# Will this change to a Trainium2 kernel pass its check?

The kernel runs 4 model parts in a row (aimv2, gmlpb, mamba370, rnnt) on the 8 cores of one Trainium2 chip. It is written with Tile and Bass and kept as a source tree under src/, which a build step joins into one file. The check builds it, runs it in the instruction-level simulator with the race detector on, and compares the outputs with a reference. The source before the change passes.

## The change

~~~diff
--- a/src/common/consts.py
+++ b/src/common/consts.py
@@ -12,6 +12,7 @@
     "scrap": (CONST + 5184, [128, 1], F32),
     "causalf": (CONST + 5504, [128, 128], F32),
     "onef": (CONST + 6016, [128, 1], F32),
+    "heads": (CONST + 6048, [12, 4], BF16),
 }
 def _fill(k, name, value):
     k.nc.gpsimd.memset(k[name][:], value)
@@ -33,6 +34,10 @@
     return _diagonals(k, "ident", 1.0)
 def rest(k):
     _fill(k, "onef", 1.0)
+    t, g = k["heads"][:], k.nc.gpsimd
+    k.pool.hold(g, k.pool(g.memset(t, 0.0)))
+    for shift in (0, -4, -8):
+        k.pool.hold(g, k.pool(g.affine_select(out=t, in_=t, compare_op=ALU.not_equal, fill=1.0, base=shift, pattern=[[-1, 4]], channel_multiplier=1)))
     _diagonals(k, "identf", 1.0)
     _diagonals(k, "fold", 1.0, 64)
     _diagonals(k, "fold4", 0.25, 32)
--- a/src/common/lanes.py
+++ b/src/common/lanes.py
@@ -18,8 +18,6 @@
     def __init__(self, items):
         self.items, self.turn = list(items), -1
         self.credit = [None] * len(self.items)
-    def restart(self):
-        self.credit = [None] * len(self.items)
     def take(self, *engines):
         self.turn += 1
         credit = self.credit[self.turn % len(self.items)]
@@ -27,6 +25,6 @@
             for engine in engines:
                 lane.hold(engine, count)
         return self.items[self.turn % len(self.items)]
-    def give(self, *credit, back=0):
-        self.credit[(self.turn - back) % len(self.items)] = credit
+    def give(self, *credit):
+        self.credit[self.turn % len(self.items)] = credit
 
--- a/src/gmlpb/dense_out.py
+++ b/src/gmlpb/dense_out.py
@@ -27,7 +27,7 @@
         finished(k, "y1", (dve, c))
         warm(k, k.bank[4], 8)
         finished(k, "send4", (dve, norm_in(k, c, k.bank[6])))
+        tap_diagonals(k)
         for _ in down_first(k, 1, k.bank[4], 22):
             pass
-        tap_diagonals(k)
 
--- a/src/mamba370/mix.py
+++ b/src/mamba370/mix.py
@@ -1,15 +1,14 @@
 from src.common.dims import A, AB, ACT, ALU, CORES, STEPS
-from src.common.lanes import Ring
 from src.mamba370.config import BEHIND, HEAD
 class Mix:
     def __init__(self, k, banks, sums):
-        self.k, self.ring, (self.rows, self.columns) = k, Ring(banks), sums
+        self.k, self.banks, (self.rows, self.columns) = k, banks, sums
         self.scaled, self.read, self.exp, self.joined = {}, {}, {}, {}
     def spread(self, h):
         k, nc = self.k, self.k.nc
-        bank = self.ring.take(nc.tensor)
-        k.act.hold(nc.tensor, self.rows)
-        c = k.pe(nc.tensor.matmul(bank[:], k["identf"][0:4, h:h + 1].to_broadcast([4, 128]), k["run"][:], start=True, stop=True))
+        bank = self.banks[h % 2]
+        k.act.hold(nc.tensor, self.exp[h - 2][1] if h > 1 else self.rows)
+        c = k.pe(nc.tensor.matmul(bank[:], k["heads"][:, h:h + 1].to_broadcast([12, 128]), k["run3"][:], start=True, stop=True))
         self.scaled[h] = (bank, c)
     def fade(self, h):
         k, nc, rc, i = self.k, self.k.nc, self.k["runc"], h % 2
@@ -28,7 +27,6 @@
         for a, (lo, cols) in enumerate(BEHIND):
             last = nc.scalar.activation(k[f"fdo{i}"][:, lo:lo + cols], bank[:, 128 * a + 128:512], ACT.Exp, bias=rc[:, a, h:h + 1])
         self.exp[h] = (diag, k.act(last))
-        self.ring.give((k.act, self.exp[h][1]))
     def join(self, h):
         k, nc, i = self.k, self.k.nc, h % 2
         k.act.hold(nc.vector, self.exp[h][1])
--- a/src/mamba370/plan.py
+++ b/src/mamba370/plan.py
@@ -14,7 +14,8 @@
     "u": (W + 28672, [128, 4, T], BF16),
     "zs": (W + 9728, [128, 2, T], BF16),
     **{n: (EXTRA + 64 * i, [128, 4, 4], F32) for i, n in enumerate(("xb", "ab", "da", "runp"))},
-    "run": (W + 47872, [4, T], F32),
+    "parts": (EXTRA + 256, [128, 4, 12], BF16),
+    "run3": (W + 47872, [12, T], BF16),
     "th0": (W + 49920, [128, T], BF16),
     "th1": (W + 50944, [128, T], BF16),
     "runc": (W + 51968, [128, 4, 4], F32),
--- a/src/mamba370/sequence.py
+++ b/src/mamba370/sequence.py
@@ -32,6 +32,7 @@
         p.conv(1)
         k.dve.hold(nc.tensor, mix.columns)
         p.gate(0, k.bank[7])
+        mix.spread(2)
         mix.fade(1)
         mix.join(0)
         k.dve.hold(nc.tensor, got)
@@ -39,11 +40,10 @@
         vd = link.values(k, p.u[1], k.bank[1])
         mix.acc = k.bank[3:5]
         mix.product(0, vd)
-        mix.spread(2)
         mix.fade(2)
+        mix.spread(3)
         mix.join(1)
         mix.product(1, vd)
-        mix.spread(3)
         mix.fade(3)
         p.gate(1, k.bank[2])
         k.stream.release("wf", k.pe, k.pe.n)
--- a/src/mamba370/steps.py
+++ b/src/mamba370/steps.py
@@ -1,4 +1,4 @@
-from src.common.dims import ACT, ALU
+from src.common.dims import ACT, ALU, BF16
 from src.mamba370.config import DT, T
 def wide(t):
     return t.unsqueeze(1).to_broadcast([128, 4, 4])
@@ -24,17 +24,25 @@
     return dve(nc.vector.scalar_tensor_tensor(da[:], dt[:], -1.0, wide(k["hf"][:]), ALU.mult, ALU.mult))
 def running_sum(k, ready, bank, row_bank):
     nc, pe, act, dve = k.nc, k.pe, k.act, k.dve
-    da, runp = k["da"][:].rearrange("p r h -> p (r h)"), k["runp"]
+    da, runp, parts = k["da"][:].rearrange("p r h -> p (r h)"), k["runp"], k["parts"]
     dve.hold(nc.tensor, ready)
     nc.tensor.matmul(bank[:, 16:32], k["causalf"][:], da, start=True, stop=False, skip_group_check=True)
     for r in (3, 2, 1):
         last = nc.tensor.matmul(bank[:, 32 - 4 * r:32], k["onef"][:].to_broadcast([128, 128]), da[:, 0:4 * r], start=False, stop=r == 1, skip_group_check=True)
     pe.hold(nc.vector, pe(last))
-    c = dve(nc.vector.tensor_copy(runp[:], bank[:, 16:32].rearrange("p (r h) -> p r h", r=4)))
+    total = bank[:, 16:32].rearrange("p (r h) -> p r h", r=4)
+    dve(nc.vector.tensor_copy(parts[:, :, 0:4], total))
+    dve.hold(nc.vector)
+    dve(nc.vector.tensor_tensor(runp[:], total, parts[:, :, 0:4], ALU.subtract))
+    dve.hold(nc.vector)
+    dve(nc.vector.tensor_copy(parts[:, :, 4:8], runp[:]))
+    dve.hold(nc.vector)
+    c = dve(nc.vector.tensor_tensor(parts[:, :, 8:12], runp[:], parts[:, :, 4:8], ALU.subtract))
     dve.hold(nc.tensor, c)
+    rows = row_bank[:].bitcast(BF16)
     for r in range(4):
-        last = nc.tensor.transpose(row_bank[0:4, 128 * r:128 * r + 128], runp[:, r, :], k["identf"][:])
+        last = nc.tensor.transpose(rows[0:12, 128 * r:128 * r + 128], parts[:, r, :], k["ident"][:])
     pe.hold(nc.scalar, pe(last))
-    rows = act(nc.scalar.copy(k["run"][:], row_bank[0:4, 0:T]))
-    return rows, dve(nc.vector.tensor_scalar(k["runc"][:], bank[:, 16:32].rearrange("p (r h) -> p r h", r=4), -1.0, None, ALU.mult))
+    copied = act(nc.scalar.copy(k["run3"][:], rows[0:12, 0:T]))
+    return copied, dve(nc.vector.tensor_scalar(k["runc"][:], total, -1.0, None, ALU.mult))
 
--- a/src/schedule.py
+++ b/src/schedule.py
@@ -35,10 +35,9 @@
     exchange.send(k, (k["recv3"][:], k["send3"][:], "R f S q t -> S f R q t"))
     dense_out(k)
     exchange.send(k, (k["recv4"][:], k["send4"][:], "R p q l -> S p R q l"))
-    y1, = outputs.gather(k, ("y1_all", k["y1"][:]))
     sequence(k)
     exchange.send(k, (k["recv5"][:], k["send5"][:], "R p S f l -> S p R f l"))
-    first, rest = outputs.gather(k, ("y0_first", k["y0_0"][:]), ("y0_rest", k["y0_1"][:]))
+    y1, first, rest = outputs.gather(k, ("y1_all", k["y1"][:]), ("y0_first", k["y0_0"][:]), ("y0_rest", k["y0_1"][:]))
     last(k)
     outputs.store(k, outs[1], y1, ABC)
     y2, = outputs.gather(k, ("y2_all", k["y2"][:]))
~~~

## Review

The change adds the constant heads, the tiles parts and run3, and removes Ring from mix.py. What offsets and sizes do the constants have, and which rows lie near CONST + 6048?

~~~text
$ cat -n src/common/consts.py | sed -n '1,43p'
1	from src.common.arena import CONST
2	from src.common.dims import ALU, BF16, F32, SEQ, STEPS
3	PLAN = {
4	    "ident": (CONST, [128, 128], BF16),
5	    "ones": (CONST + 256, [128, 128], BF16),
6	    "causal": (CONST + 512, [128, 128], BF16),
7	    "identf": (CONST + 768, [128, 128], F32),
8	    "sel": (CONST + 1280, [128, STEPS, 32], BF16),
9	    "eps": (CONST + 2944, [128, 1], F32),
10	    "fold": (CONST + 2976, [128, 128], F32),
11	    "fold4": (CONST + 4672, [128, 128], F32),
12	    "scrap": (CONST + 5184, [128, 1], F32),
13	    "causalf": (CONST + 5504, [128, 128], F32),
14	    "onef": (CONST + 6016, [128, 1], F32),
15	}
16	def _fill(k, name, value):
17	    k.nc.gpsimd.memset(k[name][:], value)
18	def _diagonals(k, name, fill, step=128):
19	    t, g = k[name][:], k.nc.gpsimd
20	    c = k.pool(g.memset(t, 0.0))
21	    k.pool.hold(g, c)
22	    for shift in range(step - 128, 128, step):
23	        c = k.pool(g.affine_select(out=t, in_=t, compare_op=ALU.not_equal, fill=fill, base=shift, pattern=[[-1, 128]], channel_multiplier=1))
24	        k.pool.hold(g, c)
25	    return c
26	def _causal(k, name):
27	    t, g = k[name][:], k.nc.gpsimd
28	    k.pool.hold(g, k.pool(g.memset(t, 1.0)))
29	    k.pool(g.affine_select(out=t, in_=t, compare_op=ALU.is_ge, fill=0.0, base=0, pattern=[[1, 128]], channel_multiplier=-1))
30	def first(k):
31	    _fill(k, "eps", 1e-5)
32	    _fill(k, "ones", 1.0)
33	    return _diagonals(k, "ident", 1.0)
34	def rest(k):
35	    _fill(k, "onef", 1.0)
36	    _diagonals(k, "identf", 1.0)
37	    _diagonals(k, "fold", 1.0, 64)
38	    _diagonals(k, "fold4", 0.25, 32)
39	    _causal(k, "causal")
40	    _causal(k, "causalf")
41	    t, g = k["sel"], k.nc.gpsimd
42	    k.pool.hold(g, k.pool(g.memset(t[:], 0.0)))
43	    k.pool(g.affine_select(out=t[:, :, 0:SEQ], in_=t[:, :, 0:SEQ], compare_op=ALU.not_equal, fill=1.0, base=0, pattern=[[-SEQ, STEPS], [-1, SEQ]], channel_multiplier=1))
~~~

The change also edits src/mamba370/plan.py, the mamba memory table. What offsets and sizes stand there for the tiles near EXTRA + 256 and W + 47872?

~~~text
$ cat -n src/mamba370/plan.py | sed -n '1,38p'
1	from src.common.arena import EXTRA, RECV
2	from src.common.arena import WORK as W
3	from src.common.dims import AB, BF16, CORES, F32
4	from src.mamba370.config import DIM, T
5	PLAN = {
6	    "dtap": (W + 41728, [128, 16, 128], BF16),
7	    "hn": (W + 16896, [AB, 512], BF16),
8	    "mjunk": (W + 17920, [AB, 512], BF16),
9	    "send4": (W + 18944, [128, 4, AB], BF16),
10	    "mstats": (W + 64896, [128, 8], F32),
11	    "recv4": (RECV + 8704, [128, CORES, 4, AB], BF16),
12	    "mhT": (W + 20448, [128, 4, T], BF16),
13	    "pre": (W + 24544, [128, 4, 516], BF16),
14	    "u": (W + 28672, [128, 4, T], BF16),
15	    "zs": (W + 9728, [128, 2, T], BF16),
16	    **{n: (EXTRA + 64 * i, [128, 4, 4], F32) for i, n in enumerate(("xb", "ab", "da", "runp"))},
17	    "run": (W + 47872, [4, T], F32),
18	    "th0": (W + 49920, [128, T], BF16),
19	    "th1": (W + 50944, [128, T], BF16),
20	    "runc": (W + 51968, [128, 4, 4], F32),
21	    "dtc": (W + 52032, [128, 4, 4], F32),
22	    "vd": (W + 52096, [128, 4, 4, 64], BF16),
23	    "gtd": (W + 54144, [128, 4, 128], BF16),
24	    "gto": (W + 55168, [128, 768], BF16),
25	    "fdd0": (W + 56704, [128, 4, 128], BF16),
26	    "fdo0": (W + 57728, [128, 768], BF16),
27	    "fdo1": (W + 16896, [128, 768], BF16),
28	    "fdd1": (W + 18432, [128, 4, 128], BF16),
29	    "dg": (W + 59264, [128, 4, 128], F32),
30	    **{f"ltd{i}": (W + 61312 + 1024 * i, [128, 4, 128], BF16) for i in range(2)},
31	    **{f"lto{i}": (W + (63360 if i == 0 else 8192), [128, 768], BF16) for i in range(2)},
32	    "mix": (W + 6144, [128, T], F32),
33	    "send5": (EXTRA + 6144, [128, CORES, 2, AB], BF16),
34	    "recv5": (RECV + 12800, [128, CORES, 2, AB], BF16),
35	    "mg": (W + 24576, [128, 16, AB], BF16),
36	    "sq": (W + 26624, [128, 16, AB], BF16),
37	    "y2": (W + 22528, [AB, DIM], BF16),
38	}
~~~

The change and the two lists gave heads at CONST + 6048, just past onef at CONST + 6016, and parts at EXTRA + 256, past runp at EXTRA + 192. Where does the region after CONST begin in arena.py, and how large is EXTRA?

~~~text
$ cat -n src/common/arena.py | sed -n '1,19p'
1	from concourse import mybir
2	from src.common.dims import BF16, F32
3	KB = 1024
4	TOTAL = 206 * KB
5	CONST = 0
6	RECV = 6 * KB
7	WORK = 22 * KB
8	RING = 86 * KB
9	SLOT = 8 * KB
10	SLOTS = 14
11	EXTRA = RING + SLOT * SLOTS
12	class Arena:
13	    def __init__(self, nc):
14	        self.nc = nc
15	        self.slab = nc.alloc_sbuf_tensor("arena", [128, TOTAL], mybir.dt.uint8)
16	        self.base = 16512
17	        self.bank = [nc.alloc_psum_tensor(f"bank{b}", [128, 512], F32) for b in range(8)]
18	    def place(self, name, offset, shape, dtype=BF16):
19	        return self.nc.alloc_sbuf_tensor_at(name, list(shape), dtype, offset=self.base + offset)
~~~

arena.py closed the sizes: RECV starts at 6144 and heads takes bytes 6048 to 6056; EXTRA lies after RING and holds 8 KB up to TOTAL. In what order does schedule.py run the sections, and what surrounds the moved gather of y1?

~~~text
$ cat -n src/schedule.py | sed -n '1,48p'
1	from src.aimv2 import loads as aimv2_loads
2	from src.aimv2.attention import attention
3	from src.aimv2.dense import dense
4	from src.common import exchange, outputs, vectors
5	from src.common.dims import AB, ABC
6	from src.common.section import section
7	from src.gmlpb import loads as gmlpb_loads
8	from src.gmlpb.dense_out import dense_out
9	from src.gmlpb.spatial import spatial
10	from src.mamba370 import loads as mamba_loads
11	from src.mamba370.sequence import sequence
12	from src.rnnt.last import last
13	from src.rnnt import loads as rnnt_loads
14	LOADS = [*gmlpb_loads.POSITION, *aimv2_loads.FIRST, *mamba_loads.W_IN, *aimv2_loads.DOWN[0], *gmlpb_loads.W_IN, *gmlpb_loads.W_OUT,
15	         *aimv2_loads.DOWN[1], *mamba_loads.W_OUT[0], *rnnt_loads.GATES, *mamba_loads.W_OUT[1], *rnnt_loads.DENSE]
16	SLOT = [*range(14), 1,
17	        0, 2, 3,
18	        4, 5, 6,
19	        7, 8, 9, 10, 11,
20	        12, 13, 1,
21	        0, 2,
22	        7, 8, 9, 10,
23	        11, 3,
24	        7, 8, 0, 2, 11]
25	def run(k):
26	    outs = k.outs
27	    attention(k)
28	    turn = "R e S t -> S e R t"
29	    exchange.send(k, (k["recv1a"][:], k["send1a"][:], turn), (k["recv1b"][:], k["send1b"][:], turn))
30	    with section(k, "vectors"):
31	        vectors.turn(k, k.bank[4:6])
32	    dense(k)
33	    exchange.send(k, (k["recv2"][:], k["gvn"][:].rearrange("p (s f) -> p s f", s=8), "R t S f -> S t R f"))
34	    spatial(k)
35	    exchange.send(k, (k["recv3"][:], k["send3"][:], "R f S q t -> S f R q t"))
36	    dense_out(k)
37	    exchange.send(k, (k["recv4"][:], k["send4"][:], "R p q l -> S p R q l"))
38	    y1, = outputs.gather(k, ("y1_all", k["y1"][:]))
39	    sequence(k)
40	    exchange.send(k, (k["recv5"][:], k["send5"][:], "R p S f l -> S p R f l"))
41	    first, rest = outputs.gather(k, ("y0_first", k["y0_0"][:]), ("y0_rest", k["y0_1"][:]))
42	    last(k)
43	    outputs.store(k, outs[1], y1, ABC)
44	    y2, = outputs.gather(k, ("y2_all", k["y2"][:]))
45	    outputs.store(k, outs[0], first, ABC)
46	    outputs.store_last(k, outs[0], rest)
47	    outputs.store(k, outs[2], y2, AB)
48	    outputs.store_halves(k, outs[3], outputs.gather_halves(k, k["y3"]))
~~~

The mamba sequence is the one that calls mix.spread and mix.fade. In which order did it call them before, and which banks and holds does it pass?

~~~text
$ cat -n src/mamba370/sequence.py | sed -n '1,60p'
1	from src.aimv2.down import down_rest
2	from src.common.feed import Feed, warm
3	from src.common.section import behind, finished, section
4	from src.mamba370 import link
5	from src.mamba370.mix import Mix
6	from src.mamba370.project import Project, in_order
7	from src.mamba370.steps import running_sum, softplus, step_sizes
8	EXP = "exp_and_others"
9	def sequence(k):
10	    nc = k.nc
11	    with section(k, "mamba_sequence"):
12	        p = Project(k, k.bank[1:3], k.bank[3:5])
13	        for lane, c in in_order(k):
14	            lane.hold(nc.tensor, c)
15	        ready = step_sizes(k, k.bank[7])
16	        k.pe.hold(nc.sync)
17	        k.stream.issue("mwo10")
18	        nc.scalar.preload_act_table_set(EXP)
19	        p.tile(2, nc.vector, k.dve)
20	        ready = softplus(k, ready)
21	        p.tile(3, nc.scalar, k.act)
22	        p.tile(0, nc.vector, k.dve)
23	        mix = Mix(k, k.bank[5:7], running_sum(k, ready, k.bank[7], k.bank[0]))
24	        p.conv(2)
25	        p.tile(1, nc.scalar, k.act)
26	        mix.spread(0)
27	        p.conv(3)
28	        mix.fade(0)
29	        mix.spread(1)
30	        p.conv(0)
31	        got, copied = link.links(k, [(k.dve, p.u[3]), (k.act, mix.rows), *p.evac.values()], [k.bank[1], k.bank[2], k.bank[0]])
32	        p.conv(1)
33	        k.dve.hold(nc.tensor, mix.columns)
34	        p.gate(0, k.bank[7])
35	        mix.fade(1)
36	        mix.join(0)
37	        k.dve.hold(nc.tensor, got)
38	        k.act.hold(nc.tensor, copied)
39	        vd = link.values(k, p.u[1], k.bank[1])
40	        mix.acc = k.bank[3:5]
41	        mix.product(0, vd)
42	        mix.spread(2)
43	        mix.fade(2)
44	        mix.join(1)
45	        mix.product(1, vd)
46	        mix.spread(3)
47	        mix.fade(3)
48	        p.gate(1, k.bank[2])
49	        k.stream.release("wf", k.pe, k.pe.n)
50	        mix.join(2)
51	        first = mix.finish(0, nc.gpsimd, k.pool)
52	        mix.product(2, vd)
53	        warm(k, k.bank[0], 4)
54	        mix.join(3)
55	        mix.product(3, vd)
56	        end = mix.finish(1, nc.vector, k.dve)
57	        finished(k, "send5", (k.dve, end), (k.pool, first))
58	        behind(k)
59	        k.stream.issue("mwo11")
60	        Feed(down_rest(k, k.bank[0])).drain()
~~~

sequence.py showed spread(0) and spread(1) on banks 5 and 6, and spread(2) after product(0); the change puts it before fade(1). schedule.py showed y1 gathered right after exchange 4. What do fade and join read and write, and what held the ring's banks?

~~~text
$ cat -n src/mamba370/mix.py | sed -n '1,59p'
1	from src.common.dims import A, AB, ACT, ALU, CORES, STEPS
2	from src.common.lanes import Ring
3	from src.mamba370.config import BEHIND, HEAD
4	class Mix:
5	    def __init__(self, k, banks, sums):
6	        self.k, self.ring, (self.rows, self.columns) = k, Ring(banks), sums
7	        self.scaled, self.read, self.exp, self.joined = {}, {}, {}, {}
8	    def spread(self, h):
9	        k, nc = self.k, self.k.nc
10	        bank = self.ring.take(nc.tensor)
11	        k.act.hold(nc.tensor, self.rows)
12	        c = k.pe(nc.tensor.matmul(bank[:], k["identf"][0:4, h:h + 1].to_broadcast([4, 128]), k["run"][:], start=True, stop=True))
13	        self.scaled[h] = (bank, c)
14	    def fade(self, h):
15	        k, nc, rc, i = self.k, self.k.nc, self.k["runc"], h % 2
16	        bank, c = self.scaled[h]
17	        k.pe.hold(nc.vector, c)
18	        k.dve.hold(nc.vector, self.columns)
19	        k.dve.hold(nc.scalar, self.columns)
20	        if h:
21	            k.act.hold(nc.vector, self.exp[h - 1][0])
22	        for a in range(4):
23	            last = nc.vector.tensor_scalar(k["dg"][:, a, :], bank[:, 128 * a:128 * a + 128], rc[:, a, h:h + 1], 0.0, ALU.add, ALU.min)
24	        n = k.dve(last)
25	        k.pe.hold(nc.scalar, c)
26	        k.dve.hold(nc.scalar, max(n, self.joined.get(h - 2, 0)))
27	        diag = k.act(nc.scalar.activation(k[f"fdd{i}"][:], k["dg"][:], ACT.Exp))
28	        for a, (lo, cols) in enumerate(BEHIND):
29	            last = nc.scalar.activation(k[f"fdo{i}"][:, lo:lo + cols], bank[:, 128 * a + 128:512], ACT.Exp, bias=rc[:, a, h:h + 1])
30	        self.exp[h] = (diag, k.act(last))
31	        self.ring.give((k.act, self.exp[h][1]))
32	    def join(self, h):
33	        k, nc, i = self.k, self.k.nc, h % 2
34	        k.act.hold(nc.vector, self.exp[h][1])
35	        if h > 1:
36	            k.pe.hold(nc.vector, self.read[h - 2])
37	        k.dve(nc.vector.tensor_tensor(k[f"ltd{i}"][:], k[f"fdd{i}"][:], k["gtd"][:], ALU.mult))
38	        self.joined[h] = k.dve(nc.vector.tensor_tensor(k[f"lto{i}"][:], k[f"fdo{i}"][:], k["gto"][:], ALU.mult))
39	    def product(self, h, ready):
40	        k, nc, i = self.k, self.k.nc, h % 2
41	        out = self.acc[h // 2][HEAD * i:HEAD * i + HEAD, :]
42	        k.dve.hold(nc.tensor, max(self.joined[h], ready))
43	        for a in range(4):
44	            last = nc.tensor.matmul(out[:, 128 * a:128 * a + 128], k["vd"][:, a, h, :], k[f"ltd{i}"][:, a, :], start=a == 0, stop=False, skip_group_check=True)
45	            if a < 3:
46	                lo, cols = BEHIND[a]
47	                last = nc.tensor.matmul(out[:, 128 * a + 128:512], k["vd"][:, a, h, :], k[f"lto{i}"][:, lo:lo + cols], start=False, stop=a == 2, skip_group_check=True)
48	        self.read[h] = k.pe(last)
49	    def finish(self, f, engine, lane):
50	        k, nc, mix, send, zs = self.k, self.k.nc, self.k["mix"], self.k["send5"], self.k["zs"]
51	        k.pe.hold(nc.vector, self.read[2 * f + 1])
52	        if f:
53	            k.pool.hold(nc.vector)
54	        c = k.dve(nc.vector.scalar_tensor_tensor(mix[:], k["u"][:, f, :], k["skip"][:, f:f + 1], self.acc[f][:], ALU.mult, ALU.add))
55	        k.dve.hold(engine, c)
56	        view = lambda t: t.rearrange("p (i c j) -> p c i j", i=STEPS, c=CORES)
57	        lane(engine.tensor_tensor(send[:, :, f, 0:A].rearrange("p c (i j) -> p c i j", i=STEPS), view(mix[:, 0:480]), view(zs[:, f, 0:480]), ALU.mult))
58	        view = lambda t: t.rearrange("p (c j) -> p c j", c=CORES)
59	        return lane(engine.tensor_tensor(send[:, :, f, A:AB], view(mix[:, 480:512]), view(zs[:, f, 480:512]), ALU.mult))
~~~

sequence.py showed running_sum on banks 7 and 0 and Mix on banks 5 and 6. What are the lines of steps.py that the change splits into parts, and which waits lie before them?

~~~text
$ cat -n src/mamba370/steps.py | sed -n '1,39p'
1	from src.common.dims import ACT, ALU
2	from src.mamba370.config import DT, T
3	def wide(t):
4	    return t.unsqueeze(1).to_broadcast([128, 4, 4])
5	def step_sizes(k, bank):
6	    nc, pe, act, dve = k.nc, k.pe, k.act, k.dve
7	    xb, ab = k["xb"], k["ab"]
8	    for r in range(4):
9	        for kt in range(4):
10	            last = nc.tensor.matmul(bank[:, 4 * r:4 * r + 4], k["mhT"][:, kt, 128 * r:128 * r + 128], k["wf"][:, kt, DT:DT + 4], start=kt == 0, stop=kt == 3)
11	    pe.hold(nc.vector, pe(last))
12	    c = dve(nc.vector.tensor_tensor(xb[:], bank[:, 0:16].rearrange("p (r h) -> p r h", r=4), wide(k["hdt"][:, 0, :]), ALU.add))
13	    dve.hold(nc.scalar, c)
14	    for func, extra in ((ACT.Abs, {}), (ACT.Exp, {"scale": -1.0}), (ACT.Ln, {"bias": 1.0})):
15	        act.hold(nc.scalar)
16	        c = act(nc.scalar.activation(ab[:], (xb if func is ACT.Abs else ab)[:], func, **extra))
17	    return c
18	def softplus(k, ready):
19	    nc, dve = k.nc, k.dve
20	    xb, ab, da, dt = k["xb"], k["ab"], k["da"], k["dtc"]
21	    k.act.hold(nc.vector, ready)
22	    dve(nc.vector.scalar_tensor_tensor(dt[:], xb[:], 0.0, ab[:], ALU.max, ALU.add))
23	    dve.hold(nc.vector)
24	    return dve(nc.vector.scalar_tensor_tensor(da[:], dt[:], -1.0, wide(k["hf"][:]), ALU.mult, ALU.mult))
25	def running_sum(k, ready, bank, row_bank):
26	    nc, pe, act, dve = k.nc, k.pe, k.act, k.dve
27	    da, runp = k["da"][:].rearrange("p r h -> p (r h)"), k["runp"]
28	    dve.hold(nc.tensor, ready)
29	    nc.tensor.matmul(bank[:, 16:32], k["causalf"][:], da, start=True, stop=False, skip_group_check=True)
30	    for r in (3, 2, 1):
31	        last = nc.tensor.matmul(bank[:, 32 - 4 * r:32], k["onef"][:].to_broadcast([128, 128]), da[:, 0:4 * r], start=False, stop=r == 1, skip_group_check=True)
32	    pe.hold(nc.vector, pe(last))
33	    c = dve(nc.vector.tensor_copy(runp[:], bank[:, 16:32].rearrange("p (r h) -> p r h", r=4)))
34	    dve.hold(nc.tensor, c)
35	    for r in range(4):
36	        last = nc.tensor.transpose(row_bank[0:4, 128 * r:128 * r + 128], runp[:, r, :], k["identf"][:])
37	    pe.hold(nc.scalar, pe(last))
38	    rows = act(nc.scalar.copy(k["run"][:], row_bank[0:4, 0:T]))
39	    return rows, dve(nc.vector.tensor_scalar(k["runc"][:], bank[:, 16:32].rearrange("p (r h) -> p r h", r=4), -1.0, None, ALU.mult))
~~~

The change removes Ring.restart and the back argument from lanes.py and uses hold. How does hold count, and what does hold without a count wait for?

~~~text
$ cat -n src/common/lanes.py | sed -n '1,31p'
1	class Lane:
2	    def __init__(self, tc, name):
3	        self.sem, self.n, self.seen = tc.alloc_semaphore(name), 0, {}
4	    def restart(self):
5	        self.n, self.seen = 0, {}
6	    def __call__(self, inst, by=1):
7	        inst.then_inc(self.sem, by)
8	        self.n += by
9	        return self.n
10	    def dma(self, inst):
11	        return self(inst, 16)
12	    def hold(self, engine, count=None):
13	        count = self.n if count is None else count
14	        if count > self.seen.get(engine.engine, 0):
15	            engine.wait_ge(self.sem, count)
16	            self.seen[engine.engine] = count
17	class Ring:
18	    def __init__(self, items):
19	        self.items, self.turn = list(items), -1
20	        self.credit = [None] * len(self.items)
21	    def restart(self):
22	        self.credit = [None] * len(self.items)
23	    def take(self, *engines):
24	        self.turn += 1
25	        credit = self.credit[self.turn % len(self.items)]
26	        for lane, count in credit or ():
27	            for engine in engines:
28	                lane.hold(engine, count)
29	        return self.items[self.turn % len(self.items)]
30	    def give(self, *credit, back=0):
31	        self.credit[(self.turn - back) % len(self.items)] = credit
~~~

mix.py, steps.py and lanes.py showed banks 5 and 6 guarded by exp[h-2][1], and give called at once after it. Is Ring.restart or the back argument, which the change removes, called elsewhere in src/, and who else names run, parts, heads or tap_diagonals?

~~~text
$ grep -rnE 'restart|back=|Ring\(|"run"|parts|heads|"runp"|tap_diagonals|"identf"|consts' src
src/main.py:3:from src.common.consts import PLAN as CONSTS
src/aimv2/attention.py:7:from src.common import consts, vectors
src/aimv2/attention.py:21:        ready = consts.first(k)
src/aimv2/attention.py:53:        consts.rest(k)
src/aimv2/attention.py:73:        scores.ring = Ring(k.bank[0:2])
src/aimv2/scores.py:6:        self.k, self.ring, self.copied, self.row_count, self.used = k, Ring(banks), copied, {}, {}
src/aimv2/gate_up.py:12:    banks = Ring([(k.bank[2 * i], k.bank[2 * i + 1]) for i in range(2)])
src/common/section.py:5:        lane.restart()
src/common/section.py:6:    k.stream.restart()
src/common/stream.py:13:    def restart(self):
src/common/stream.py:28:            name, _, parts = self.loads[self.next]
src/common/stream.py:30:            for where, src in parts(k):
src/common/lanes.py:4:    def restart(self):
src/common/lanes.py:21:    def restart(self):
src/common/lanes.py:30:    def give(self, *credit, back=0):
src/common/consts.py:7:    "identf": (CONST + 768, [128, 128], F32),
src/common/consts.py:36:    _diagonals(k, "identf", 1.0)
src/common/norms.py:9:def row_stats(k, st, x, n, parts, ready=()):
src/common/norms.py:13:    for i in range(parts):
src/common/norms.py:16:    c = dve(nc.vector.bn_aggr(st[0:n, 0:2], st[0:n, 8:8 + 6 * parts]))
src/gmlpb/dense_out.py:6:from src.mamba370.weights import tap_diagonals
src/gmlpb/dense_out.py:32:        tap_diagonals(k)
src/gmlpb/loads.py:7:    def parts(k):
src/gmlpb/loads.py:14:    return parts
src/mamba370/mix.py:6:        self.k, self.ring, (self.rows, self.columns) = k, Ring(banks), sums
src/mamba370/mix.py:12:        c = k.pe(nc.tensor.matmul(bank[:], k["identf"][0:4, h:h + 1].to_broadcast([4, 128]), k["run"][:], start=True, stop=True))
src/mamba370/project.py:15:        self.k, self.ring, self.conv_ring, self.evac, self.turned = k, Ring(banks), Ring(conv_banks), {}, 0
src/mamba370/plan.py:16:    **{n: (EXTRA + 64 * i, [128, 4, 4], F32) for i, n in enumerate(("xb", "ab", "da", "runp"))},
src/mamba370/plan.py:17:    "run": (W + 47872, [4, T], F32),
src/mamba370/steps.py:27:    da, runp = k["da"][:].rearrange("p r h -> p (r h)"), k["runp"]
src/mamba370/steps.py:36:        last = nc.tensor.transpose(row_bank[0:4, 128 * r:128 * r + 128], runp[:, r, :], k["identf"][:])
src/mamba370/steps.py:38:    rows = act(nc.scalar.copy(k["run"][:], row_bank[0:4, 0:T]))
src/mamba370/weights.py:19:def tap_diagonals(k):
src/rnnt/loads.py:3:    def parts(k):
src/rnnt/loads.py:10:    return parts
~~~

The change to schedule.py moves only the gather of y1; its tile must then live through sequence. Where is y1 placed in the gmlpb plan, and which of the tiles there cover W + 47872 to 48896?

~~~text
$ grep -rnE '"[a-z0-9_{}]+": \(W|f"[a-z0-9_{}]+": \(|"y[0-9][a-z0-9_]*"|for i|for n|RECV \+|WPP|EXTRA' src/gmlpb
src/gmlpb/dense_in.py:15:    x, st, xn = k["y0_0"], k["gstats"], k["gxn"]
src/gmlpb/dense_in.py:59:        for i in range(cnt):
src/gmlpb/dense_in.py:61:            for name, c0, n in _weight(k, f, TILE):
src/gmlpb/dense_in.py:74:        for i in range(cnt):
src/gmlpb/plan.py:1:from src.common.arena import EXTRA, RECV
src/gmlpb/plan.py:5:WPP = [W + 12352, W + 13888, W + 16640, W + 18176, *(EXTRA + 1536 * i for i in range(4))]
src/gmlpb/plan.py:7:    **{f"wpp{i}": (WPP[i], [ABC, CORES, ABC], BF16) for i in range(8)},
src/gmlpb/plan.py:8:    "y1": (W + 15552, [ABC, DIM], BF16),
src/gmlpb/plan.py:10:    "gs": (W + 41728, [ABC, HALF], BF16),
src/gmlpb/plan.py:11:    "bs": (W + 44800, [ABC, HALF], BF16),
src/gmlpb/plan.py:12:    "brow": (W + 47872, [128, HALF], BF16),
src/gmlpb/plan.py:13:    "gxn": (W + 50976, [ABC, DIM], BF16),
src/gmlpb/plan.py:15:    "gstats": (W + 52768, [ABC, 32], F32),
src/gmlpb/plan.py:16:    "gv": (W + 52896, [ABC, HALF], F32),
src/gmlpb/plan.py:17:    "send3": (W + 52896, [ABC, CORES, 2, ABC], BF16),
src/gmlpb/plan.py:18:    "prod": (W + 55968, [ABC, 16, ABC], BF16),
src/gmlpb/plan.py:19:    "gvn": (W + 59040, [ABC, HALF], BF16),
src/gmlpb/plan.py:21:    "recv2": (RECV + 2560, [ABC, CORES, 192], BF16),
src/gmlpb/plan.py:22:    "recv3": (RECV + 5632, [ABC, CORES, 2, ABC], BF16),
src/gmlpb/dense_out.py:10:        side, prod, y = k["recv3"][:].rearrange("p c q t -> p (c q) t"), k["prod"], k["y1"]
src/gmlpb/dense_out.py:26:        c = dve(nc.vector.tensor_tensor(y[:], k.bank[5][0:ABC, :], k["y0_0"][:, 0:512], ALU.add))
src/gmlpb/dense_out.py:27:        finished(k, "y1", (dve, c))
~~~

The gmlpb plan gave y1 at W + 15552, below wpp2 at W + 16640. Ring.restart has no caller by a literal name of a ring. What do section, finished and behind do with the lanes and tiles?

~~~text
$ cat -n src/common/section.py | sed -n '1,27p'
1	from contextlib import contextmanager
2	@contextmanager
3	def section(k, name):
4	    for lane in k.lanes:
5	        lane.restart()
6	    k.stream.restart()
7	    k.used, k.early, done = {}, {}, {}
8	    with k.tc.tile_critical(name=name, done=done):
9	        yield
10	        ends = [(lane, lane.n) for lane in k.lanes if lane.n and lane not in k.loose]
11	        for tensor_name, tensor in k.used.items():
12	            for lane, count in k.early.get(tensor_name, ends):
13	                done.setdefault((lane.sem, count), []).append(tensor[:])
14	        for lane in k.lanes:
15	            if lane.n:
16	                done.setdefault((lane.sem, lane.n), [])
17	    k.used = None
18	def finished(k, names, *at):
19	    for n in [names] if isinstance(names, str) else names:
20	        k.early[n] = at
21	def behind(k):
22	    t = k["scrap"]
23	    k.dve(k.nc.vector.memset(t[0:1, 0:1], 0.0))
24	    k.act(k.nc.scalar.copy(t[32:33, 0:1], k["eps"][32:33, :]))
25	    if k.pool.n:
26	        k.pool.hold(k.nc.gpsimd)
27	        k.pool(k.nc.gpsimd.memset(t[64:65, 0:1], 0.0))
~~~

section.py holds the lane restarts. How does exchange.send issue its collectives, now that y1 joins the later one?

~~~text
$ cat -n src/common/exchange.py | sed -n '1,8p'
1	def send(k, *moves):
2	    with k.tc.collective(replica_groups=[list(range(8))], shared_outs=[m[0] for m in moves], sems=len(moves)) as cc:
3	        for sem, (out, src, pattern) in zip(cc.sems, moves):
4	            pattern, *sizes = pattern.split(";")
5	            how = "rearrange" if "S" in pattern.split("->")[0] else "repeat"
6	            sizes = {name: int(n) for name, n in (s.split("=") for s in sizes)}
7	            count = cc.remote_dma_broadcast_einops(out, src, remote_sem=sem, sizes=sizes or None, **{how: pattern})
8	            cc.wait_inc(sem, count, acquire=[out])
~~~

The section lines showed lanes restarting per section and finished giving y1 its own end (dve, c). exchange.py allots one semaphore per move, but no line read gives the bound on a collective's semaphores; that point stays open. Does the changed kernel pass the check?

## Verdict

1. Alteration: run becomes a three-part BF16 sum, two spreads move earlier, dtap is written earlier, y1 is gathered after sequence.
2. Memory: heads takes CONST + 6048 to 6056, before RECV at 6144. parts takes EXTRA + 256 to 352, past runp's end at 256; send5 starts at EXTRA + 6144. run3 ends at W + 48896, before th0 at 49920.
3. Banks: Ring guarded bank 5 by exp[0] and bank 6 by exp[1]. Now exp[h-2][1] does. spread(2) follows fade(0), spread(3) follows fade(1); each fade holds scalar for its vector reads, so both readers are covered.
4. parts: each dependent vector step has a dve hold; tensor holds the last count. heads has ones at p = j, j+4, j+8, matching the column order.
5. Weightiest: y1 must survive sequence. It fills W + 15552 to 16576; the mamba tiles nearest are zs, ending at 11776 (T taken as 512 from the slices), and hn and fdo1 at 16896. finished keeps its end.
6. Open: the number bounding sems=3 was not shown. Refusal is unlikely, so a pass is likely.

Forecast: passes.

## The check

~~~text
tile_stack_aimv2_gmlpb_mamba370_rnnt.py: 51 modules, 1925 lines
Relative error of output 0 in the simulator: 3.386e-03
Relative error of output 1 in the simulator: 5.303e-03
Relative error of output 2 in the simulator: 7.127e-03
Relative error of output 3 in the simulator: 8.396e-03
1 passed
~~~

## What the pass rests on

The changed kernel passed, with the largest relative error 8.396e-03 on output 3, so none of the hazards weighed in the verdict showed in this run and sems=3 was accepted. Does safety rest on the act hold in spread, which replaced Ring's credit, or does another wait on nc.tensor already cover the reads of banks 5 and 6 by fade?

The hold on exp[h - 2][1] in Mix.spread keeps the matmul of spread(2) off bank 5 until fade(0) has read it on vector and scalar, and spread(3) off bank 6 until fade(1) has. The patch waits for rows alone, an older act count. Ahead of spread(2), links, conv and the columns hold in sequence.py hold tensor for evac, u[3], rows and columns, all counted before fade(0), so the overwrite of bank 5 loses its order against the scalar reads, and the race detector should name that bank.

~~~diff
--- a/src/mamba370/mix.py
+++ b/src/mamba370/mix.py
@@ -7,7 +7,7 @@
     def spread(self, h):
         k, nc = self.k, self.k.nc
         bank = self.banks[h % 2]
-        k.act.hold(nc.tensor, self.exp[h - 2][1] if h > 1 else self.rows)
+        k.act.hold(nc.tensor, self.rows)
         c = k.pe(nc.tensor.matmul(bank[:], k["heads"][:, h:h + 1].to_broadcast([12, 128]), k["run3"][:], start=True, stop=True))
         self.scaled[h] = (bank, c)
     def fade(self, h):
~~~

The build should succeed, and the simulator's race detector should stop the run with a data race on bank 5: the matmul of spread(2) writes while the reads of fade(0) on vector or scalar are unordered with it.

~~~text
tile_stack_aimv2_gmlpb_mamba370_rnnt.py: 51 modules, 1925 lines
E   concourse.bass_interp.WorkerRaceCondition: Worker process crashed during simulation: 1 (exit code 1), 2 (exit code 1), 3 (exit code 1), 4 (exit code 1), 5 (exit code 1), 6 (exit code 1), 7 (exit code 1), 8 (exit code 1)
E   Worker 1 raised bass_rust.PsumBankConflict: PSUM bank conflict (core 0): PE WRITE(bank5) and the earlier Activation READ(bank5) both use PSUM bank 5, partitions 0-31, and nothing orders them: the earlier instruction is Activation instruction #136 and engine PE is only synchronized with Activation instructions through #134. Two engines may not access one 2048-byte PSUM bank within the same 32-partition quadrant at the same time, reads included and whether or not their bytes overlap (here partitions 0-127 on Activation and 0-127 on PE): the bank is one single-ported RAM per partition and the hardware does not arbitrate. On trn2 the NEFF runs to completion and NRT reports TRAINIUM_NC_ERROR_TYPE_PSUM_COLLISION (NRT_EXEC_COMPLETED_WITH_ERR, code 1004), a colliding read can return corrupted data and a colliding Activation or DVE write is mostly dropped; measured for every pairing of a PE write, an Activation read or write and a DVE read or write in one block, clean across quadrants and across banks. Order the two with a semaphore wait, or put them on different banks. (neuron-cc's sched
E   Prior Instruction I-2500 : ACT Activation out=[dt.bfloat16@timed_kernel/fdo0_2499_set:[[768, 128], [1, 384]]] in=[dt.float32@bank5_set+128:[[512, 128], [1, 384]], dt.float32@timed_kernel/runc_2458_set:[[16, 128], [1, 1]], 1, 0] func=ActivationFunctionType.Exp  layer=timed_kernel
E   Current Instruction I-2549 :  PE Matmult out=[dt.float32@bank5_set:[[512, 128], [1, 512]]] in=[dt.bfloat16@timed_kernel/run3_2456_set:[[512, 12], [1, 512]], dt.bfloat16@timed_kernel/heads_504_set+2:[[4, 12], [0, 128]]] start_tensor_calc=True stop_tensor_calc=True tile_size=(32, 128) tile_position=(0, 0)  update:S[pe]++1 layer=timed_kernel
E   Prior READ AP: PhysicalAccessPattern(ap=[[512, 128], [1, 384]], offset=128, dtype=dt.float32, dynamic_ap_info=None, memref='bank5', memsetref='bank5_set', shape_register=None, bass_ap=None)
E   Current WRITE AP: PhysicalAccessPattern(ap=[[512, 128], [1, 512]], offset=0, dtype=dt.float32, dynamic_ap_info=None, memref='bank5', memsetref='bank5_set', shape_register=None, bass_ap=None)
E   Prior Instruction Traceback:
E     File "test_sim_stack_aimv2_gmlpb_mamba370_rnnt.py", line 1161, in test_tile_stack_aimv2_gmlpb_mamba370_rnnt
E       _rtest()
E     File "test_sim_stack_aimv2_gmlpb_mamba370_rnnt.py", line 867, in test_tile_stack_aimv2_gmlpb_mamba370_rnnt
E       _ret = tile_stack_aimv2_gmlpb_mamba370_rnnt_kernel(tc, ins, outs)
E     File "src/main.py:26, in tile_stack_aimv2_gmlpb_mamba370_rnnt_kernel
E       schedule__run(k)
E     File "src/schedule.py:38, in schedule__run
E       mamba370_sequence__sequence(k)
E     File "src/mamba370/sequence.py:28, in mamba370_sequence__sequence
E       mix.fade(0)
E     File "src/mamba370/mix.py:28, in fade
E       last = nc.scalar.activation(k[f"fdo{i}"][:, lo:lo + cols], bank[:, 128 * a + 128:512], common_dims__ACT.Exp, bias=rc[:, a, h:h + 1])
E   Current Instruction Traceback:
E     File "test_sim_stack_aimv2_gmlpb_mamba370_rnnt.py", line 1161, in test_tile_stack_aimv2_gmlpb_mamba370_rnnt
E       _rtest()
E     File "test_sim_stack_aimv2_gmlpb_mamba370_rnnt.py", line 867, in test_tile_stack_aimv2_gmlpb_mamba370_rnnt
E       _ret = tile_stack_aimv2_gmlpb_mamba370_rnnt_kernel(tc, ins, outs)
E     File "src/main.py:26, in tile_stack_aimv2_gmlpb_mamba370_rnnt_kernel
E       schedule__run(k)
E     File "src/schedule.py:38, in schedule__run
E       mamba370_sequence__sequence(k)
E     File "src/mamba370/sequence.py:35, in mamba370_sequence__sequence
E       mix.spread(2)
E     File "src/mamba370/mix.py:11, in spread
E       c = k.pe(nc.tensor.matmul(bank[:], k["heads"][:, h:h + 1].to_broadcast([12, 128]), k["run3"][:], start=True, stop=True))
E   (The other workers' errors are in this exception's `raised`, and on stderr.)
1 failed
~~~

## Why

The changed kernel passed, as forecast. In src/mamba370/mix.py, Mix.spread for h > 1 holds nc.tensor on the act lane for exp[h - 2][1], so spread(2) writes bank 5 after fade(0) has read it. With that hold changed to rows and no Ring credit in its place, the run failed: worker 1 raised PsumBankConflict between the matmul of spread(2) and the Activation read of bank 5 in fade(0), instruction #136, while PE was synchronized with Activation through #134. That error names neither the vector reads nor bank 6, and no run isolates the parts holds, the moved tap_diagonals or the later gather of y1. In these runs spread(2), moved ahead of the hold on copied, reused bank 5 safely with a direct wait for exp[0][1] in the version that passed, and failed without it.

Read before the verdict: src/common/consts.py:1-43, src/mamba370/plan.py:1-38, src/common/arena.py:1-19, src/schedule.py:1-48, src/mamba370/sequence.py:1-60, src/mamba370/mix.py:1-59, src/mamba370/steps.py:1-39, src/common/lanes.py:1-31, src/common/section.py:1-27, src/common/exchange.py:1-8.
